# Will this change to a Trainium2 kernel pass its check?

The kernel runs 3 model parts in a row (internvit, dcn, santa) on the 8 cores of one Trainium2 chip. It is written with Tile and Bass and kept as a source tree under src/, which a build step joins into one file. The check builds it, runs it in the instruction-level simulator with the race detector on, and compares the outputs with a reference. The source before the change passes.

## The change

~~~diff
--- a/src/dcn/flow.py
+++ b/src/dcn/flow.py
@@ -10,10 +10,11 @@
     env.exchange.scatter(sb["dcn_hid1r"][:], sb["dcn_hid1"][:])
 def branches(env):
     ring, norm = env.banks.ring("dcn"), Norm(env, env.banks.ring("dcn_small"))
-    env.stream.enter("dcn_cross1", depth=8, behind="third left", upto="sa_wdown_1")
+    env.stream.enter("dcn_cross1", depth=8, behind="third left")
     rest.cross1(env, ring, norm)
     rest.deep2(env, ring, norm)
-    env.stream.enter("dcn_deep2", depth=8, after=["dcn_hid2s"], upto="sa_wdown_3")
+    env.exchange.leave()
+    env.stream.enter("dcn_deep2", depth=8, after=["dcn_hid2s"], upto="sa_wdown_4")
     norm.inverse()
     return ring, norm
 def last(env, ring, norm):
@@ -21,5 +22,5 @@
     y0 = results.FirstHalfOfY0(env)
     y0.turn()
     y0.copy(0)
-    return y0, rest.deep3(env, ring, {3: [lambda: results.turn_second_half_of_y0(env)]})
+    return y0, rest.deep3(env, ring, {3: [lambda: results.rows_of_y0s_second_half(env)]})
 
--- a/src/internvit/back.py
+++ b/src/internvit/back.py
@@ -28,7 +28,6 @@
     finish.total(env, 0, env.banks.ring("iv_small"))
     env.exchange.gather(env.sb["dcn_xT"][:], env.sb["iv_yT0"][:], "R p c t -> S p R c t")
     mlp.down(env, 1, banks)
-    send_part(env, 1)
     warm.keep(env, banks[2], 2, env.sb["iv_hid1_0"][:])
 def finish_second(env):
     finish.total(env, 1, env.banks.ring("y0_1"))
--- a/src/internvit/plan.py
+++ b/src/internvit/plan.py
@@ -60,8 +60,8 @@
     out += halves("iv_h2all", [128, 8, 8, 64], BF16, ("iv_values", "iv_proj1"), up)
     for m in range(4):
         out += [Buf(f"iv_hid{b}_{m}", [128, 512], BF16, up[b], down[b]) for b in (0, 1)]
-    out += halves("iv_part", [128, 8, 8, 64], BF16, down, ("iv_up1", "dcn_cross1"))
-    out += halves("iv_recv", [128, 8, 512], BF16, ("iv_proj1", "iv_up1"), finish)
+    out += halves("iv_part", [128, 8, 8, 64], BF16, down, ("iv_up1", "dcn_deep2"))
+    out += halves("iv_recv", [128, 8, 512], BF16, ("iv_proj1", "dcn_cross1"), finish)
     out += [Buf("iv_yT0", [128, 8, 64], BF16, "iv_finish0", "dcn_cross1"), Buf("iv_yT1", [128, 8, 64], BF16, "iv_finish1", "dcn_deep3")]
     return out
 
--- a/src/results.py
+++ b/src/results.py
@@ -33,11 +33,12 @@
         env.nc.gpsimd.memset(env.sb[yT][:, :, PAIR:], 0.0)
 def turn_y1(env):
     copy_twice(env, Y1, Y1.turn(env, env.banks.ring("y1"), env.sb["dcn_y1"]), env.nc.scalar.copy)
-def turn_second_half_of_y0(env):
+def rows_of_y0s_second_half(env):
     copy_twice(env, Y0[1], Y0[1].turn(env, env.banks.ring("y0_1"), [env.sb["iv_yT1"]]), env.nc.scalar.copy)
-def send_second_half_of_y0(env):
+    send(env, Y0[1])
+def send_y1(env):
     env.nc.gpsimd.keepalive_nop([env.nc.gpsimd.lower_ap(env.sb["sa_hall"][:])])
-    send(env, Y0[1])
+    send(env, Y1)
 def send(env, rows):
     env.exchange.send_to_zero(rows.slots(env), rows.whole(env), rows.mine(env))
 def store_y1(env):
--- a/src/santa/flow.py
+++ b/src/santa/flow.py
@@ -25,12 +25,13 @@
     results.turn_y1(env)
     y0.turn()
     y0.copy(3)
-    results.send_second_half_of_y0(env)
     y0.store([(results.Y0[1], env.outs[0], CUTS[1])], ["sa_hall"])
     results.clear_y2(env)
-def perceptron(env):
+    return statistics
+def perceptron(env, statistics):
     sb, banks = env.sb, env.banks.ids("sa_up")
-    results.send(env, results.Y1)
+    statistics.send()
+    results.send_y1(env)
     warm.keep(env, env.banks.ids("sa_warm")[0], 2, sb["sa_wup_0"][:, 0, 0:512])
     spread = norm.Spread(env)
     spread.combine()
--- a/src/santa/norm.py
+++ b/src/santa/norm.py
@@ -29,7 +29,8 @@
             self.nc.tensor.matmul(out, self.weights, self.sb["sa_sq"][:, m, :], start=m == 0, stop=m == HALF - 1)
         for i, ps in enumerate((self.means, self.squares)):
             self.nc.scalar.copy(stats[:, i, :], ps[0:1].rearrange("p s t -> p (s t)"))
-        self.env.exchange.gather(self.sb["sa_statsr"][:], stats[:], "R p k t -> S p R k t")
+    def send(self):
+        self.env.exchange.gather(self.sb["sa_statsr"][:], self.sb["sa_stats"][:], "R p k t -> S p R k t")
 class Spread:
     def __init__(self, env):
         self.env, self.nc, self.sb = env, env.nc, env.sb
--- a/src/santa/plan.py
+++ b/src/santa/plan.py
@@ -16,7 +16,7 @@
         Buf("sa_c", [128, 8, 48], BF16, "sa_norm", "sa_norm"),
         Buf("sa_sq", [128, 8, 48], BF16, "sa_norm", "sa_norm"),
         Buf("sa_stats", [1, 2, 48], F32, "sa_norm", "sa_finish"),
-        Buf("sa_statsr", [1, 8, 2, 48], F32, "dcn_cross1", "sa_up"),
+        Buf("sa_statsr", [1, 8, 2, 48], F32, "sa_norm", "sa_up"),
         Buf("sa_scratch", [1, 2, 4, 48], F32, "sa_up", "sa_up"),
         Buf("sa_rows", [1, 2, 4, 48], F32, "sa_up", "sa_up"),
         Buf("sa_rows_parts", [1, 2, 2, 4, 48], BF16, "sa_up", "sa_up"),
--- a/src/schedule.py
+++ b/src/schedule.py
@@ -57,14 +57,15 @@
         front.attention(env, units, steps, folds)
     with meet([sb[n][:] for n in ("iv_h2all1", "iv_recv0")], 2, "second"):
         back.first_half(env)
-    with meet([sb[n][:] for n in ("dcn_xT", "iv_recv1", "dcn_hid1r", "dcn_x1r")], 4, "third"):
+    with meet([sb[n][:] for n in ("dcn_xT", "dcn_x1r", "dcn_hid1r")], 3, "third"):
         back.second_half(env)
         dcn_flow.columns(env)
     env.order.mark("third left", env.exchange.left)
-    with meet([sb[n][:] for n in ("dcn_statsr", "dcn_hid2s", "sa_hall", "sa_statsr", results.Y0[1].name)], 6, "fourth"):
+    with meet([sb[n][:] for n in ("iv_recv1", "dcn_statsr", "dcn_hid2s", results.Y0[1].name, "sa_hall")], 6, "fourth"):
+        back.send_part(env, 1)
         ring, norm = dcn_flow.branches(env)
         back.finish_second(env)
-        sa_flow.tokens(env, norm, *dcn_flow.last(env, ring, norm))
-    with meet([sb[n][:] for n in (results.Y1.name, "sa_recv0", "sa_recv1", results.Y2[0].name)], 5, "fifth"):
-        sa_flow.perceptron(env)
+        statistics = sa_flow.tokens(env, norm, *dcn_flow.last(env, ring, norm))
+    with meet([sb[n][:] for n in ("sa_statsr", results.Y1.name, "sa_recv0", "sa_recv1", results.Y2[0].name)], 6, "fifth"):
+        sa_flow.perceptron(env, statistics)
 
~~~

## Review

The diff adds env.exchange.leave() in src/dcn/flow.py, lowers the third meet to 3 and raises the fifth to 6. This grep starts from those names: where are meet, leave, left, enter, gather and send_to_zero defined, and which lines call them across src?

~~~text
$ grep -rnE 'meet\(|leave\(|\.left|def left|enter\(|gather\(|scatter\(|send_to_zero\(|class Exchange|class Order|def mark' src
src/internvit/proj.py:36:    def center(self):
src/internvit/norm_in.py:16:def center(env, t, engine="dve"):
src/internvit/norm_in.py:30:            center(env, t - 1, "act")
src/internvit/norm_in.py:32:    center(env, 3)
src/internvit/norm_in.py:37:        center(env, t - 1)
src/internvit/norm_in.py:39:    center(env, 7)
src/internvit/front.py:10:    def center(self):
src/internvit/front.py:12:        self.norm.center()
src/internvit/front.py:16:        self.env.exchange.gather(sb[f"iv_h2all{half}"][:], sb[f"iv_h2{half}"][:], "R p c t -> S p R c t")
src/internvit/front.py:65:    env.exchange.scatter(sb[f"iv_mixr{half}"][:], sb["iv_mixT"][:, half])
src/internvit/front.py:67:        env.stream.enter("iv_attend0", depth=8, after=["iv_mixr0"], upto="dcn_wd3_7")
src/internvit/front.py:69:        env.stream.enter("iv_up0", depth=8, after=["iv_h2all0", "iv_mixr1"], upto="sa_wup_7")
src/internvit/back.py:6:    env.exchange.scatter(env.sb[f"iv_recv{half}"][:], env.sb[f"iv_part{half}"][:].rearrange("p s n t -> p s (n t)"))
src/internvit/back.py:14:    second.center()
src/internvit/back.py:29:    env.exchange.gather(env.sb["dcn_xT"][:], env.sb["iv_yT0"][:], "R p c t -> S p R c t")
src/schedule.py:41:    env.stream.enter("load", depth=8, upto="dcn_wd2_7")
src/schedule.py:55:    with meet([sb[n][:] for n in ("iv_mixr0", "iv_mixr1", "iv_h2all0")], 3, "first"):
src/schedule.py:58:    with meet([sb[n][:] for n in ("iv_h2all1", "iv_recv0")], 2, "second"):
src/schedule.py:60:    with meet([sb[n][:] for n in ("dcn_xT", "iv_recv1", "dcn_hid1r", "dcn_x1r")], 4, "third"):
src/schedule.py:63:    env.order.mark("third left", env.exchange.left)
src/schedule.py:64:    with meet([sb[n][:] for n in ("dcn_statsr", "dcn_hid2s", "sa_hall", "sa_statsr", results.Y0[1].name)], 6, "fourth"):
src/schedule.py:68:    with meet([sb[n][:] for n in (results.Y1.name, "sa_recv0", "sa_recv1", results.Y2[0].name)], 5, "fifth"):
src/dcn/flow.py:8:    env.exchange.scatter(sb["dcn_x1r"][:], sb["dcn_x1"][:])
src/dcn/flow.py:10:    env.exchange.scatter(sb["dcn_hid1r"][:], sb["dcn_hid1"][:])
src/dcn/flow.py:13:    env.stream.enter("dcn_cross1", depth=8, behind="third left", upto="sa_wdown_1")
src/dcn/flow.py:16:    env.stream.enter("dcn_deep2", depth=8, after=["dcn_hid2s"], upto="sa_wdown_3")
src/common/stream.py:30:    def enter(self, stage, depth=1, behind=None, after=(), upto=None):
src/common/order.py:3:class Order:
src/common/order.py:6:    def mark(self, name, inst):
src/common/exchange.py:4:class Exchange:
src/common/exchange.py:6:        self.tc, self.cc, self.left = tc, None, None
src/common/exchange.py:14:                self.leave()
src/common/exchange.py:15:    def leave(self):
src/common/exchange.py:18:        self.left = self.cc.wait_inc(self.cc.sems[0], inc, acquire_for_writing=new, block_collective=True)
src/common/exchange.py:27:    def gather(self, out, mine, pattern="R p f -> S p R f"):
src/common/exchange.py:29:    def scatter(self, out, mine, pattern="R p S f -> S p R f"):
src/common/exchange.py:41:    def send_to_zero(self, slots, whole, mine):
src/results.py:42:    env.exchange.send_to_zero(rows.slots(env), rows.whole(env), rows.mine(env))
src/santa/norm.py:32:        self.env.exchange.gather(self.sb["sa_statsr"][:], stats[:], "R p k t -> S p R k t")
src/santa/flow.py:13:    env.exchange.gather(env.sb["sa_hall"][:], env.sb["sa_x"][:], "R p c t -> S p R c t")
(43 lines in all)
~~~

The grep answered: leave is at src/common/exchange.py:15, left is set at line 18, and gather, scatter and send_to_zero follow in that file. What does meet wait for, does a second leave() pass harmlessly, and what do the sends increment?

~~~text
$ cat -n src/common/exchange.py | sed -n '1,60p'
1	from contextlib import contextmanager
2	from src.common.rank import CORES, GROUP
3	from src.common.routes import Route, arms
4	class Exchange:
5	    def __init__(self, tc):
6	        self.tc, self.cc, self.left = tc, None, None
7	    @contextmanager
8	    def open(self, landing, transfers, stream):
9	        with self.tc.collective(replica_groups=GROUP, shared_outs=landing, sems=transfers + 1, stream=stream) as self.cc:
10	            self.used, self.sources, self.counted = 0, [], 0
11	            yield
12	            assert self.used == transfers, (self.used, transfers)
13	            if len(self.sources) > self.counted:
14	                self.leave()
15	    def leave(self):
16	        new, self.counted = self.sources[self.counted :], len(self.sources)
17	        inc = len(new) * self.tc.nc.gpsimd.remote_dma_broadcast_local_sem_inc
18	        self.left = self.cc.wait_inc(self.cc.sems[0], inc, acquire_for_writing=new, block_collective=True)
19	    def next_sem(self):
20	        self.used += 1
21	        return self.cc.sems[self.used]
22	    def _broadcast(self, out, mine, **form):
23	        sem = self.next_sem()
24	        inc = self.cc.remote_dma_broadcast_einops(out, mine, remote_sem=sem, local_sem=self.cc.sems[0], **form)
25	        self.sources.append(mine)
26	        self.cc.wait_inc(sem, inc, acquire=[out])
27	    def gather(self, out, mine, pattern="R p f -> S p R f"):
28	        self._broadcast(out, mine, repeat=pattern)
29	    def scatter(self, out, mine, pattern="R p S f -> S p R f"):
30	        self._broadcast(out, mine, rearrange=pattern)
31	    def swap(self, landing, mine, slots=False, ahead=None):
32	        sem, local = self.next_sem(), self.next_sem() if ahead is True else None
33	        for arm, rank in arms(self.tc):
34	            to, out = Route(arm, rank ^ 1), landing[:, rank % 2, :] if slots else landing
35	            self.cc.remote_dma(out, mine, remote_sem=sem, local_sem=local, pid=to.pid, routing_id=to.routing_id, dma_engine_mask=to.engines)
36	            self.cc.wait_inc(sem, Route(arm, rank, rank ^ 1).engines.bit_count(), acquire=[landing])
37	            if ahead not in (None, True):
38	                left, source = ahead
39	                self.cc.wait_inc(left, to.engines.bit_count(), acquire_for_writing=[source], block_collective=True)
40	        return local, mine
41	    def send_to_zero(self, slots, whole, mine):
42	        sem = self.next_sem()
43	        for arm, rank in arms(self.tc):
44	            to = Route(arm, 0)
45	            if rank:
46	                self.cc.remote_dma(slots[rank], mine, remote_sem=sem, pid=to.pid, routing_id=to.routing_id, dma_engine_mask=to.engines)
47	            else:
48	                arrivals = sum(Route(arm, 0, sender).engines.bit_count() for sender in range(1, CORES))
49	                self.cc.wait_inc(sem, arrivals, acquire=[whole])
~~~

The same grep showed the five meets at src/schedule.py:55 to 68 and the mark "third left" at line 63. In which order do the stages run there, and where is each stage named that the changed plans use as a first or last stage?

~~~text
$ cat -n src/schedule.py | sed -n '1,75p'
1	from contextlib import ExitStack
2	from src import results
3	from src.common import consts, vectors
4	from src.common.arena import Arena
5	from src.common.banks import Banks
6	from src.common.env import Env
7	from src.common.kinds import ENG, PSUM
8	from src.common.tables import LN_EXP
9	from src.dcn import config as dcn_config
10	from src.dcn import first as dcn_first
11	from src.dcn import flow as dcn_flow
12	from src.dcn import plan as dcn_plan
13	from src.dcn import weights as dcn_weights
14	from src.internvit import back, front, qkv
15	from src.internvit import config as iv_config
16	from src.internvit import plan as iv_plan
17	from src.internvit import weights as iv_weights
18	from src.santa import config as sa_config
19	from src.santa import flow as sa_flow
20	from src.santa import plan as sa_plan
21	from src.santa import weights as sa_weights
22	STAGES = ["load", "iv_norm", "iv_values", "iv_attend0", "iv_proj0", "iv_proj1", "iv_up0", "iv_down0"]
23	STAGES += ["iv_up1", "iv_finish0", "iv_down1", "dcn_first", "dcn_cross1", "dcn_deep2", "iv_finish1", "dcn_deep3", "dcn_join"]
24	STAGES += ["sa_norm", "sa_up", "sa_down", "sa_finish"]
25	def run(tc, ins, outs):
26	    with ExitStack() as stack:
27	        pool = stack.enter_context(tc.tile_pool(name="arena", bufs=1))
28	        psum = stack.enter_context(tc.tile_pool(name="banks", bufs=1, space=PSUM))
29	        weights = iv_weights.weights(ins) + dcn_weights.weights(ins) + sa_weights.weights(ins)
30	        bufs = consts.buffers(STAGES[0], STAGES[-1]) + vectors.buffers(STAGES[0], STAGES[-1])
31	        bufs += iv_plan.buffers() + dcn_plan.buffers() + sa_plan.buffers() + results.buffers()
32	        bufs += [b for w in weights for b in w.buffers()]
33	        env = Env(tc, ins, outs, Arena(pool, STAGES, bufs), Banks(psum, iv_plan.BANKS, dcn_plan.BANKS, sa_plan.BANKS))
34	        env.stream.add(iv_weights.first_loads(ins), weights)
35	        stack.enter_context(tc.manual_schedule(engines={ENG.PE, ENG.Activation, ENG.DVE, ENG.Pool, ENG.SP}))
36	        setup(env)
37	        layers(env)
38	def setup(env):
39	    env.tables.use(LN_EXP)
40	    env.rank.on(env.nc.scalar)
41	    env.stream.enter("load", depth=8, upto="dcn_wd2_7")
42	    iv_weights.early_vectors(env)
43	    qkv.prepare(env)
44	    for page, prefix, names in (
45	        (0, "internvit", iv_config.VECTORS),
46	        (0, "dcn", dcn_config.VECTORS),
47	        (1, "dcn", dcn_config.MORE_VECTORS),
48	        (1, "santa", sa_config.VECTORS),
49	    ):
50	        for v in names:
51	            env.vectors.load(page, f"{prefix}_{v}", env.ins[f"{prefix}_{v}"][:], env.nc.gpsimd)
52	def layers(env):
53	    sb, meet = env.sb, env.exchange.open
54	    units, steps = front.keys_and_values(env)
55	    with meet([sb[n][:] for n in ("iv_mixr0", "iv_mixr1", "iv_h2all0")], 3, "first"):
56	        folds = [lambda: dcn_first.fold(env, "dcn_wd1"), lambda: dcn_first.fold(env, "dcn_wc0"), lambda: dcn_first.bias_plus_one(env)]
57	        front.attention(env, units, steps, folds)
58	    with meet([sb[n][:] for n in ("iv_h2all1", "iv_recv0")], 2, "second"):
59	        back.first_half(env)
60	    with meet([sb[n][:] for n in ("dcn_xT", "iv_recv1", "dcn_hid1r", "dcn_x1r")], 4, "third"):
61	        back.second_half(env)
62	        dcn_flow.columns(env)
63	    env.order.mark("third left", env.exchange.left)
64	    with meet([sb[n][:] for n in ("dcn_statsr", "dcn_hid2s", "sa_hall", "sa_statsr", results.Y0[1].name)], 6, "fourth"):
65	        ring, norm = dcn_flow.branches(env)
66	        back.finish_second(env)
67	        sa_flow.tokens(env, norm, *dcn_flow.last(env, ring, norm))
68	    with meet([sb[n][:] for n in (results.Y1.name, "sa_recv0", "sa_recv1", results.Y2[0].name)], 5, "fifth"):
69	        sa_flow.perceptron(env)
~~~

src/schedule.py:22-24 gave the stage order, and src/common/exchange.py:15-18 showed leave() waiting on sems[0] for the uncounted sources and releasing them. Open hazards: iv_part1 and weights sharing bytes, the sems[0] count, sa_hall's life in the fifth meet, Pool blocking. What do depth, behind, after and upto mean in Stream.enter (src/common/stream.py:30)?

~~~text
$ cat -n src/common/stream.py | sed -n '1,80p'
1	from collections import Counter
2	from src.common.arena import Buf
3	from src.common.kinds import BF16
4	RING = 8
5	class Weight:
6	    def __init__(self, name, w, need, last, per=1, early="load", folded=None):
7	        self.name, self.w, self.per = name, w, per
8	        self.k, self.n = w.shape
9	        self.early, self.need, self.last, self.folded = early, need, last, folded
10	    def buffers(self):
11	        n, shape, whole = self.k // 128 // self.per, [128, self.per, self.n], (self.last, self.need)
12	        ends = [(self.folded, self.folded) if self.folded and 2 * i >= n else whole for i in range(n)]
13	        return [Buf(f"{self.name}_{i}", shape, BF16, None, *ends[i], self.early) for i in range(n)]
14	    def loads(self):
15	        rows = 128 * self.per
16	        for i in range(self.k // rows):
17	            yield f"{self.name}_{i}", self.w[i * rows : (i + 1) * rows, :].rearrange("(c p) n -> p c n", p=128)
18	class Stream:
19	    def __init__(self, env):
20	        self.env = env
21	        self.sems = [env.tc.alloc_semaphore(f"stream{i}") for i in range(RING)]
22	        self.turn = 0
23	        self.waiting, self.per = [], {}
24	    def add(self, first, weights):
25	        self.per = {w.name: w.per for w in weights}
26	        self.waiting = first + [load for w in weights for load in w.loads()]
27	    def chunk(self, name, c):
28	        per = self.per[name]
29	        return self.env.sb[f"{name}_{c // per}"][:, c % per, :]
30	    def enter(self, stage, depth=1, behind=None, after=(), upto=None):
31	        plan, names = self.env.sb.plan, [name for name, _ in self.waiting]
32	        n = next((i for i, name in enumerate(names) if name == upto or plan.at[plan.born[name]] > plan.at[stage]), len(names))
33	        now, self.waiting = self.waiting[:n], self.waiting[n:]
34	        if now:
35	            self.issue([(self.env.sb[name][:], src) for name, src in now], depth, behind, [self.env.sb[n][:] for n in after], f"stream_{now[0][0]}")
36	    def issue(self, loads, depth, behind, after, name):
37	        nc, counts, flying, done = self.env.nc, Counter(), [], {}
38	        with self.env.tc.tile_critical(name=name, done=done) as section:
39	            if behind:
40	                self.env.order.hold(section, behind)
41	            if after:
42	                nc.sync.keepalive_nop([nc.sync.lower_ap(ap) for ap in after])
43	            for out, src in loads:
44	                if len(flying) >= depth:
45	                    nc.sync.wait_ge(*flying[-depth])
46	                sem = self.sems[self.turn % RING]
47	                self.turn += 1
48	                counts[sem.num] += 16
49	                flying.append((sem, counts[sem.num]))
50	                nc.sync.dma_start(out=out, in_=src).then_inc(sem, 16)
51	                done[flying[-1]] = [out, *after]
52	                after = []
~~~

src/common/stream.py:32 cuts the stream at upto (itself excluded) or at the first weight born after the named stage, so without upto only birth stops dcn_cross1's loads; lines 39-42 hold the section. How does the arena imported at stream.py:2 choose births and offsets, and when do two tiles share bytes?

~~~text
$ cat -n src/common/arena.py | sed -n '1,80p'
1	import random
2	from src.common.kinds import size_of
3	ALIGN = 64
4	SMALL = 2048
5	PROLOGUE = 3
6	LIMIT = 207 * 1024
7	class Buf:
8	    def __init__(self, name, shape, dtype, first, last, need=None, early=None):
9	        self.name, self.shape, self.dtype, self.first, self.last = name, list(shape), dtype, first, last
10	        self.need, self.early = need, early
11	    def bytes(self):
12	        n = size_of(self.dtype)
13	        for d in self.shape[1:]:
14	            n *= d
15	        return -(-n // ALIGN) * ALIGN
16	class Plan:
17	    def __init__(self, bufs, stages, seed):
18	        self.at = {s: i for i, s in enumerate(stages)}
19	        self.stages = stages
20	        self.placed, self.offset, self.born = [], {}, {}
21	        fixed, rng = [b for b in bufs if b.first is not None], random.Random(seed)
22	        rng.shuffle(fixed)
23	        weight = {b.name: b.bytes() * rng.uniform(1, 8) for b in fixed}
24	        fixed.sort(key=lambda b: (self.at[b.last] < PROLOGUE, -weight[b.name]))
25	        fits = all(self.put(b, self.at[b.first]) for b in fixed)
26	        born, self.lateness = 0, 0 if fits else float("inf")
27	        for b in bufs if fits else ():
28	            if b.first is None:
29	                tries = range(max(born, self.at[b.early]), self.at[b.need] + 1)
30	                born = next((s for s in tries if self.put(b, s)), len(stages))
31	                self.lateness += born * b.bytes() if born < len(stages) else float("inf")
32	    def put(self, b, born):
33	        last, n = self.at[b.last], b.bytes()
34	        assert born <= last, b.name
35	        busy = sorted((o, o + m) for o, m, lo, hi in self.placed if lo <= last and born <= hi)
36	        gaps, end = [], 0
37	        for o, e in busy + [(LIMIT, LIMIT)]:
38	            if o - end >= n:
39	                gaps.append((end, o))
40	            end = max(end, e)
41	        if not gaps:
42	            return False
43	        small = n < SMALL and b.first is not None
44	        spot = gaps[-1][1] - n if small else gaps[0][0] if b.first is None else min(gaps, key=lambda g: g[1] - g[0])[0]
45	        self.placed.append((spot, n, born, last))
46	        self.offset[b.name], self.born[b.name] = spot, self.stages[born]
47	        return True
48	def best_plan(bufs, stages, tries=200):
49	    plan = min((Plan(bufs, stages, seed) for seed in range(tries)), key=lambda p: p.lateness)
50	    assert plan.lateness < float("inf"), "arena: no plan fits"
51	    return plan
52	class Arena:
53	    def __init__(self, pool, stages, bufs):
54	        self.pool = pool
55	        self.bufs = {b.name: b for b in bufs}
56	        assert len(self.bufs) == len(bufs), "two buffers of one name"
57	        self.plan = best_plan(bufs, stages)
58	        self.tiles = {}
59	    def __getitem__(self, name):
60	        if name not in self.tiles:
61	            b = self.bufs[name]
62	            self.tiles[name] = self.pool.tile(b.shape, b.dtype, name=name, tag=name, offset=self.plan.offset[name])
63	        return self.tiles[name]
~~~

src/common/arena.py:35 counts as busy only the buffers whose stage intervals meet the new one's, so disjoint intervals can share bytes, and lines 59-63 allocate a tile at its first mention. So iv_part1's bytes can be reborn from iv_finish1 on. The diff moves the sends in src/results.py: which buffers do Y0[1] and Y1 use, for which stages, and what guards their sources?

~~~text
$ cat -n src/results.py | sed -n '1,75p'
1	from src.common.kinds import ENG
2	from src.common.routes import arms
3	from src.common.rows import PairedRows, Rows, SplitRows
4	from src.common.tokens import CUTS
5	from src.santa.config import PAIR
6	Y0 = (PairedRows("y0_0", 1024), PairedRows("y0_1", 1024))
7	Y1, Y2 = SplitRows("y1", 1024), (Rows("y2", 0, 512), Rows("y2", 64, 512))
8	def buffers():
9	    out = [Y0[0].landing("iv_finish1", "sa_finish"), Y0[1].landing("dcn_cross1", "sa_finish"), Y0[1].own("iv_finish1", "sa_up")]
10	    for rows in (Y1, Y2[0]):
11	        out += [rows.landing("sa_norm", "sa_finish"), rows.own("sa_norm", "sa_finish")]
12	    return out
13	def copy_twice(env, rows, ps, first):
14	    first(rows.mine(env), ps)
15	    env.nc.vector.tensor_copy(rows.slots(env)[0], ps)
16	class FirstHalfOfY0:
17	    def __init__(self, env):
18	        self.env, self.ring, self.turned = env, env.banks.ring("y0_0"), []
19	    def turn(self):
20	        q, xT = len(self.turned), self.env.sb["dcn_xT"]
21	        self.turned.append(Y0[0].turn(self.env, self.ring, [xT[:, 2 * q + d] for d in (0, 1)]))
22	    def copy(self, q):
23	        self.env.nc.scalar.copy(self.env.sb["y0_0"][:, q, :], self.turned[q])
24	    def store(self, others, after):
25	        for _, rank in arms(self.env.tc, (ENG.SP,)):
26	            if rank == 0:
27	                self.env.nc.sync.keepalive_nop([self.env.nc.sync.lower_ap(self.env.sb[n][:]) for n in after])
28	                Y0[0].store(self.env, self.env.outs[0], CUTS[0])
29	                for rows, out, cuts in others:
30	                    rows.store(self.env, out, cuts)
31	def clear_y2(env):
32	    for yT in ("sa_yT0", "sa_yT1"):
33	        env.nc.gpsimd.memset(env.sb[yT][:, :, PAIR:], 0.0)
34	def turn_y1(env):
35	    copy_twice(env, Y1, Y1.turn(env, env.banks.ring("y1"), env.sb["dcn_y1"]), env.nc.scalar.copy)
36	def turn_second_half_of_y0(env):
37	    copy_twice(env, Y0[1], Y0[1].turn(env, env.banks.ring("y0_1"), [env.sb["iv_yT1"]]), env.nc.scalar.copy)
38	def send_second_half_of_y0(env):
39	    env.nc.gpsimd.keepalive_nop([env.nc.gpsimd.lower_ap(env.sb["sa_hall"][:])])
40	    send(env, Y0[1])
41	def send(env, rows):
42	    env.exchange.send_to_zero(rows.slots(env), rows.whole(env), rows.mine(env))
43	def store_y1(env):
44	    for _, rank in arms(env.tc, (ENG.SP,)):
45	        if rank == 0:
46	            Y1.store(env, env.outs[1], CUTS[0])
47	def send_y2(env, half):
48	    rows = Y2[half]
49	    copy_twice(env, rows, rows.turn(env, env.banks.ring("y2"), env.sb[f"sa_yT{half}"]), env.nc.vector.tensor_copy)
50	    send(env, rows)
51	def store_y2(env):
52	    for _, rank in arms(env.tc, (ENG.SP, ENG.Activation)):
53	        for i, rows in enumerate(Y2 if rank == 0 else ()):
54	            rows.store(env, env.outs[2], i, PAIR, (env.nc.sync, env.nc.scalar))
~~~

src/results.py:9 keeps Y0[1].own from iv_finish1 to sa_up, and line 11 keeps Y1's from sa_norm to sa_finish; line 39 held the old send behind sa_hall. src/dcn/flow.py in the diff enters the stream for dcn_cross1 and dcn_deep2: which buffers does dcn_plan (src/schedule.py:12) end or begin near dcn_cross1 and dcn_deep2, beside iv_part1 and iv_recv1?

~~~text
$ cat -n src/dcn/plan.py | sed -n '8,60p'
8	        Buf("dcn_own", [128, 2, 8, 64], BF16, "dcn_first", "dcn_first"),
9	        Buf("dcn_hid1", [128, 8, 256], BF16, "dcn_first", "dcn_cross1"),
10	        Buf("dcn_hid1r", [128, 8, 256], BF16, "iv_up1", "dcn_deep2"),
11	        Buf("dcn_x1", [128, 8, 256], BF16, "dcn_first", "dcn_cross1"),
12	        Buf("dcn_x1r", [128, 8, 256], BF16, "iv_up1", "dcn_cross1"),
13	        Buf("dcn_pair", [128, 8, 2, 64], BF16, "dcn_first", "dcn_cross1"),
14	        Buf("dcn_x1own", [128, 8, 128], BF16, "dcn_cross1", "dcn_cross1"),
15	        Buf("dcn_z", [128, 4, 128], F32, "dcn_cross1", "dcn_cross1"),
16	        Buf("dcn_x2", [128, 4, 128], BF16, "dcn_cross1", "dcn_cross1"),
17	        Buf("dcn_pivot", [128, 128], F32, "dcn_cross1", "sa_norm"),
18	        Buf("dcn_x1p", [128, 4, 128], F32, "dcn_cross1", "dcn_cross1"),
19	        Buf("dcn_c", [128, 8, 128], BF16, "dcn_cross1", "sa_norm"),
20	        Buf("dcn_sq", [128, 8, 128], BF16, "dcn_cross1", "dcn_deep2"),
21	        Buf("dcn_ss", [128, 128], F32, "dcn_deep2", "dcn_deep2"),
22	        Buf("dcn_stats", [128, 2, 128], F32, "dcn_deep2", "sa_norm"),
23	        Buf("dcn_statsr", [128, 2, 128], F32, "dcn_cross1", "sa_norm"),
24	        Buf("dcn_hid2", [128, 512], BF16, "dcn_deep2", "sa_norm"),
25	        Buf("dcn_hid2s", [128, 2, 512], BF16, "dcn_cross1", "dcn_deep3"),
26	        Buf("dcn_scratch", [128, 2, 128], F32, "iv_finish1", "sa_norm"),
27	        Buf("dcn_total", [128, 128], F32, "iv_finish1", "sa_norm"),
28	        Buf("dcn_inv", [128, 128], F32, "iv_finish1", "sa_norm"),
29	        Buf("dcn_t", [128, 8, 128], F32, "iv_finish1", "sa_norm"),
30	        Buf("dcn_u", [128, 8, 128], F32, "iv_finish1", "sa_norm"),
31	        Buf("dcn_y1", [128, 8, 128], BF16, "dcn_join", "sa_finish"),
32	    ]
~~~

src/dcn/plan.py:26-30 starts dcn_scratch, dcn_total, dcn_inv, dcn_t and dcn_u at iv_finish1, the first stage after iv_part1 now ends. Starting from those names and sa_hall, sa_statsr and swap: which lines touch them, and does one touch an iv_finish1 buffer ahead of the new leave()?

~~~text
$ grep -rnE 'dcn_(scratch|total|inv|t|u)"|"sa_hall"|sa_statsr|sa_stats"|exchange\.swap|def (deep2|cross1|deep3|inverse|sums|square|total|second_half|add|send)\(|iv_part|iv_recv|stream\.enter\("sa|y0_0|upto="sa_|"sa_c"|sa_sq"' src
src/internvit/mlp.py:28:    part, groups = sb[f"iv_part{half}"], []
src/internvit/front.py:13:    def send(self):
src/internvit/front.py:69:        env.stream.enter("iv_up0", depth=8, after=["iv_h2all0", "iv_mixr1"], upto="sa_wup_7")
src/internvit/plan.py:14:    "y0_0": (0, 1, 2, 3),
src/internvit/plan.py:63:    out += halves("iv_part", [128, 8, 8, 64], BF16, down, ("iv_up1", "dcn_cross1"))
src/internvit/plan.py:64:    out += halves("iv_recv", [128, 8, 512], BF16, ("iv_proj1", "iv_up1"), finish)
src/internvit/finish.py:5:def total(env, half, ring):
src/internvit/finish.py:7:    pairs = [(env.consts.identity[:], env.sb[f"iv_recv{half}"][:, r, :]) for r in range(8)]
src/internvit/back.py:6:    env.exchange.scatter(env.sb[f"iv_recv{half}"][:], env.sb[f"iv_part{half}"][:].rearrange("p s n t -> p s (n t)"))
src/internvit/back.py:24:def second_half(env):
src/schedule.py:58:    with meet([sb[n][:] for n in ("iv_h2all1", "iv_recv0")], 2, "second"):
src/schedule.py:60:    with meet([sb[n][:] for n in ("dcn_xT", "iv_recv1", "dcn_hid1r", "dcn_x1r")], 4, "third"):
src/schedule.py:64:    with meet([sb[n][:] for n in ("dcn_statsr", "dcn_hid2s", "sa_hall", "sa_statsr", results.Y0[1].name)], 6, "fourth"):
src/dcn/norm.py:35:    def square(self, chunks):
src/dcn/norm.py:48:        return self.env.exchange.swap(sb["dcn_statsr"][:], stats[:], ahead=True)
src/dcn/norm.py:55:    def inverse(self):
src/dcn/norm.py:56:        sb, total = self.sb, self.sb["dcn_total"][:]
src/dcn/norm.py:58:        halves.combine(self.env, sb["dcn_inv"][:], total, scratch, mine, other, EPS)
src/dcn/norm.py:61:        sb, t, u = self.sb, self.sb["dcn_t"][:], self.sb["dcn_u"][:]
src/dcn/norm.py:62:        self.nc.vector.tensor_mul(u, repeat(sb["dcn_total"][:], 1, MINE), self.env.vectors.spread("dcn_g_n", 2 * OWN))
src/dcn/norm.py:64:        self.nc.vector.tensor_mul(u, t, repeat(sb["dcn_inv"][:], 1, MINE))
src/dcn/norm.py:66:        u, y1 = (sides(self.sb[name][:])[:, chunks, :, tokens] for name in ("dcn_u", "dcn_y1"))
src/dcn/flow.py:13:    env.stream.enter("dcn_cross1", depth=8, behind="third left", upto="sa_wdown_1")
src/dcn/flow.py:16:    env.stream.enter("dcn_deep2", depth=8, after=["dcn_hid2s"], upto="sa_wdown_3")
src/dcn/plan.py:26:        Buf("dcn_scratch", [128, 2, 128], F32, "iv_finish1", "sa_norm"),
src/dcn/plan.py:27:        Buf("dcn_total", [128, 128], F32, "iv_finish1", "sa_norm"),
src/dcn/plan.py:28:        Buf("dcn_inv", [128, 128], F32, "iv_finish1", "sa_norm"),
src/dcn/plan.py:29:        Buf("dcn_t", [128, 8, 128], F32, "iv_finish1", "sa_norm"),
src/dcn/plan.py:30:        Buf("dcn_u", [128, 8, 128], F32, "iv_finish1", "sa_norm"),
src/dcn/rest.py:11:def cross1(env, ring, norm):
src/dcn/rest.py:27:def deep2(env, ring, norm):
src/dcn/rest.py:37:    env.exchange.swap(env.sb["dcn_hid2s"][:], hid2, slots=True, ahead=ahead)
src/dcn/rest.py:38:def deep3(env, ring, between):
src/common/stream.py:24:    def add(self, first, weights):
src/common/softmax.py:10:def inverse(env, out, sums, scratch):
src/results.py:6:Y0 = (PairedRows("y0_0", 1024), PairedRows("y0_1", 1024))
src/results.py:18:        self.env, self.ring, self.turned = env, env.banks.ring("y0_0"), []
src/results.py:23:        self.env.nc.scalar.copy(self.env.sb["y0_0"][:, q, :], self.turned[q])
src/results.py:39:    env.nc.gpsimd.keepalive_nop([env.nc.gpsimd.lower_ap(env.sb["sa_hall"][:])])
src/results.py:41:def send(env, rows):
(56 lines in all)
~~~

The grep put dcn_total and dcn_inv under inverse() from src/dcn/norm.py:55 and dcn_t and dcn_u at lines 61-66, while its cut list did not show dcn_scratch's use or sa_hall's plan line. Does deep2 (src/dcn/rest.py:27-37) touch an iv_finish1 buffer before the new leave(), and what do the two swaps wait for?

~~~text
$ cat -n src/dcn/rest.py | sed -n '1,60p'
1	from src.common.kinds import ACT, ds
2	from src.common.matmul import accumulate
3	from src.common.tokens import OWN
4	PAIR = 2 * OWN
5	def chunk(env, out, weight, x, biases, m):
6	    cols = slice(m * 128, (m + 1) * 128)
7	    pairs = [(env.stream.chunk(weight, c)[:, cols], part) for c, part in enumerate(x)]
8	    accumulate(env.nc, out, pairs + [env.vectors.bias_pair(b, m, PAIR) for b in biases])
9	def arrived(env, name):
10	    return [env.sb[name][:, r, 128 * j : 128 * j + 128] for r in range(8) for j in (0, 1)]
11	def cross1(env, ring, norm):
12	    nc, sb = env.nc, env.sb
13	    at = (env.rank.on(nc.vector) % 2) * 4
14	    nc.vector.tensor_copy(sb["dcn_x1own"][:].rearrange("p (r j) t -> p r (j t)", j=2), sb["dcn_x1r"][:, ds(at, 4), :])
15	    for chunks in (slice(0, 4), slice(4, 6), slice(6, 8)):
16	        ps = ring.next([128, chunks.stop - chunks.start, PAIR])
17	        for m in range(chunks.start, chunks.stop):
18	            chunk(env, ps[:, m - chunks.start, :], "dcn_wc1", arrived(env, "dcn_x1r"), ["dcn_b_c1"], m)
19	        if chunks.start == 0:
20	            norm.first(ps)
21	            continue
22	        if chunks.start == 4:
23	            norm.pivot()
24	        norm.rest(ps, chunks)
25	        if chunks.start == 4:
26	            norm.center_first()
27	def deep2(env, ring, norm):
28	    ps, hid2 = ring.next([128, 4, PAIR]), env.sb["dcn_hid2"][:]
29	    for m in range(4):
30	        chunk(env, ps[:, m, :], "dcn_wd2", arrived(env, "dcn_hid1r"), ["dcn_b_d2"], m)
31	        if m == 0:
32	            ahead = norm.statistics()
33	            norm.gain()
34	    env.nc.scalar.activation(hid2, ps[:].rearrange("p m t -> p (m t)"), ACT.Relu)
35	    own = ds(env.rank.on(env.nc.vector) % 2, 1)
36	    env.nc.vector.tensor_copy(env.sb["dcn_hid2s"][:, own, :].rearrange("p o n -> p (o n)"), hid2)
37	    env.exchange.swap(env.sb["dcn_hid2s"][:], hid2, slots=True, ahead=ahead)
38	def deep3(env, ring, between):
39	    x = [env.sb["dcn_hid2s"][:, c // 4, c % 4 * PAIR : (c % 4 + 1) * PAIR] for c in range(8)]
40	    deep = []
41	    for m in range(8):
42	        if m % 4 == 0:
43	            deep.append(ring.next([128, 4, PAIR]))
44	        chunk(env, deep[-1][:, m % 4, :], "dcn_wd3", x, ["dcn_b_d3", "dcn_b_n"], m)
45	        for work in between.get(m, []):
46	            work()
47	    return deep
~~~

src/dcn/rest.py:33 showed norm.gain() running ahead of leave(), its body unread; the second swap waits for the first's local semaphore (lines 32 and 37). Which buffers do gain and inverse use, where do sa_hall and sa_statsr begin and end, who reads them, and which banks has y0_1?

~~~text
$ grep -rnE 'sa_hall|sa_stat|dcn_g_n|dcn_c"|dcn_scratch|def gain|def statistics|mul\(.*(sb|self)|"y0_1"|"sa_x"|"sa_recv|f"sa_recv|ALL_HALL|^finish|^down|finish, down|down =|finish =|def (landing|own)|Buf\(self|Buf\(f"\{self' src
src/internvit/proj.py:9:    nc.vector.tensor_mul(sb["iv_lsb_a"][:], vec.cols("internvit_ls_a"), vec.cols("internvit_b_o"))
src/internvit/proj.py:10:    nc.vector.tensor_mul(sb["iv_lsb_m"][:], vec.cols("internvit_ls_m"), vec.cols("internvit_b_down"))
src/internvit/mlp.py:15:            self.env.nc.tensor.matmul(self.ps[m][:], lhsT, h2[:, :, c, :], start=c == 0, stop=c == CHUNKS - 1)
src/internvit/plan.py:15:    "y0_1": (7,),
src/internvit/plan.py:50:    proj, up, down, finish = (("iv_proj0", "iv_proj1"), ("iv_up0", "iv_up1"), ("iv_down0", "iv_down1"), ("iv_finish0", "iv_finish1"))
src/internvit/weights.py:22:def own_rows(env):
src/internvit/scores.py:29:            self.nc.tensor.matmul(ps[:, i, :], self.sb[f"iv_max{UNITS[u][1]}"][:, i, :], self.env.consts.identity[:], start=True, stop=True)
src/internvit/scores.py:48:        self.nc.tensor.matmul(self.acc[u][:], lhsT, self.sb[f"iv_pt{tick % 4}"][:], start=t == 0, stop=t == 7)
src/internvit/back.py:34:    finish.total(env, 1, env.banks.ring("y0_1"))
src/schedule.py:64:    with meet([sb[n][:] for n in ("dcn_statsr", "dcn_hid2s", "sa_hall", "sa_statsr", results.Y0[1].name)], 6, "fourth"):
src/schedule.py:68:    with meet([sb[n][:] for n in (results.Y1.name, "sa_recv0", "sa_recv1", results.Y2[0].name)], 5, "fifth"):
src/dcn/first.py:8:def own_columns(env):
src/dcn/norm.py:14:        self.c, self.sq = self.sb["dcn_c"], self.sb["dcn_sq"]
src/dcn/norm.py:17:        self.nc.vector.tensor_mul(z, ps[:], self.sb["dcn_pair"][:, chunks].rearrange("p m s t -> p m (s t)"))
src/dcn/norm.py:25:            nc.tensor.matmul(out, self.env.consts.mean[FIRST * 128][:], sb["dcn_x2"][:, m, :], start=m == 0, stop=m == FIRST - 1)
src/dcn/norm.py:37:    def statistics(self):
src/dcn/norm.py:43:            nc.tensor.matmul(mean, weights, self.c[:, m, :], start=m == FIRST, stop=m == MINE - 1)
src/dcn/norm.py:51:            self.nc.tensor.matmul(self.squares[:], weights, self.sq[:, m, :], start=m == 0, stop=m == MINE - 1)
src/dcn/norm.py:52:    def gain(self):
src/dcn/norm.py:53:        g = self.env.vectors.spread("dcn_g_n", 2 * OWN)
src/dcn/norm.py:54:        self.nc.vector.tensor_mul(self.c[:], self.c[:], g)
src/dcn/norm.py:62:        self.nc.vector.tensor_mul(u, repeat(sb["dcn_total"][:], 1, MINE), self.env.vectors.spread("dcn_g_n", 2 * OWN))
src/dcn/norm.py:64:        self.nc.vector.tensor_mul(u, t, repeat(sb["dcn_inv"][:], 1, MINE))
src/dcn/config.py:5:PAIRED = {"dcn_w_c1": 1, "dcn_b_c1": 0, "dcn_w_d2": 1, "dcn_b_d2": 0, "dcn_w_d3": 1, "dcn_b_d3": 0, "dcn_g_n": 0, "dcn_b_n": 0}
src/dcn/plan.py:19:        Buf("dcn_c", [128, 8, 128], BF16, "dcn_cross1", "sa_norm"),
src/dcn/plan.py:26:        Buf("dcn_scratch", [128, 2, 128], F32, "iv_finish1", "sa_norm"),
src/common/stream.py:13:        return [Buf(f"{self.name}_{i}", shape, BF16, None, *ends[i], self.early) for i in range(n)]
src/common/rows.py:10:    def landing(self, first, last):
src/common/rows.py:11:        return Buf(self.name, [P, CORES, self.width], BF16, first, last)
src/common/rows.py:12:    def own(self, first, last):
src/common/rows.py:13:        return Buf(f"{self.name}_own", [P, self.width], BF16, first, last)
src/common/rows.py:35:    def landing(self, first, last):
src/common/rows.py:36:        return Buf(self.name, [P, CORES, self.width], BF16, first, last)
src/common/rows.py:37:    def own(self, first, last):
src/common/rows.py:38:        return Buf(f"{self.name}_own", [P, self.width], BF16, first, last)
src/common/rows.py:61:    def landing(self, first, last):
src/common/rows.py:62:        return Buf(self.name, [P, CORES // 2, self.width], BF16, first, last)
src/common/rows.py:63:    def own(self, first, last):
src/common/rows.py:64:        return Buf(f"{self.name}_own", [P // 2, self.width], BF16, first, last)
src/common/norms.py:24:            last = self.nc.tensor.matmul(self.ps[:, i, :], self.weights, x[:, c, :], start=c == 0, stop=c == self.chunks - 1)
(68 lines in all)
~~~

src/dcn/norm.py:52-54 closed gain: it rewrites the norm's own dcn_c, not iv_part1's successors; src/internvit/plan.py:15 gives y0_1 bank 7. The list was cut before src/santa. Until which stage do sa_hall, sa_stats and sa_statsr live, and what runs around their sends in the fourth and fifth meets?

~~~text
$ grep -rnE 'sa_hall|sa_stat|exchange|gpsimd|"sa_(recv|part|x|h|norm|yT|wup)|halves\(|stream|statistics|def |turn_y1|warm|send' src/santa
src/santa/norm.py:5:def tokens(env, chunks=slice(None)):
src/santa/norm.py:7:def prepare(env):
src/santa/norm.py:9:        env.nc.vector.tensor_copy(env.sb["sa_x"][:, :, PAIR + i], env.vectors.cols(f"santa_{name}"))
src/santa/norm.py:10:def gain(env, chunks):
src/santa/norm.py:12:    out = env.sb["sa_x"][:, chunks, 0:PAIR].rearrange("p m (s t) -> p m s t", s=2)
src/santa/norm.py:15:    def __init__(self, env, ring):
src/santa/norm.py:19:    def mean(self):
src/santa/norm.py:25:    def variance(self):
src/santa/norm.py:26:        stats = self.sb["sa_stats"]
src/santa/norm.py:32:        self.env.exchange.gather(self.sb["sa_statsr"][:], stats[:], "R p k t -> S p R k t")
src/santa/norm.py:34:    def __init__(self, env):
src/santa/norm.py:37:    def combine(self):
src/santa/norm.py:38:        mine, other = (self.sb["sa_statsr"][:, h::2].rearrange("p q k t -> p k q t") for h in (0, 1))
src/santa/norm.py:43:    def spread(self, ring):
src/santa/flow.py:2:from src.common import warm
src/santa/flow.py:7:def tokens(env, dcn, y0, deep):
src/santa/flow.py:13:    env.exchange.gather(env.sb["sa_hall"][:], env.sb["sa_x"][:], "R p c t -> S p R c t")
src/santa/flow.py:14:    env.stream.enter("sa_norm", depth=8, after=["sa_hall"])
src/santa/flow.py:15:    statistics = norm.Statistics(env, env.banks.ring("sa_small"))
src/santa/flow.py:16:    statistics.mean()
src/santa/flow.py:21:    statistics.variance()
src/santa/flow.py:25:    results.turn_y1(env)
src/santa/flow.py:28:    results.send_second_half_of_y0(env)
src/santa/flow.py:29:    y0.store([(results.Y0[1], env.outs[0], CUTS[1])], ["sa_hall"])
src/santa/flow.py:31:def perceptron(env):
src/santa/flow.py:33:    results.send(env, results.Y1)
src/santa/flow.py:34:    warm.keep(env, env.banks.ids("sa_warm")[0], 2, sb["sa_wup_0"][:, 0, 0:512])
src/santa/flow.py:45:        env.exchange.scatter(sb[f"sa_recv{half}"][:], sb[f"sa_part{half}"][:].rearrange("p s n t -> p s (n t)"))
src/santa/flow.py:46:    warm.keep(env, env.banks.ids("sa_warm")[0], 8, sb["sa_wdown_0"][:, 0, 0:512])
src/santa/flow.py:50:        results.send_y2(env, half)
src/santa/flow.py:51:        warm.keep(env, env.banks.ids("sa_warm")[0], 5 * (1 - half), sb["sa_wdown_0"][:, 0, 0:512])
src/santa/mlp.py:9:    def __init__(self, env, m):
src/santa/mlp.py:11:        hall, cols = sb["sa_hall"], slice(m * 128, (m + 1) * 128)
src/santa/mlp.py:12:        self.pairs = [(env.stream.chunk("sa_wup", HALF * h + c)[:, cols], hall[:, h::2, c, :]) for h in (0, 1) for c in range(HALF)]
src/santa/mlp.py:13:        self.out, self.pre, self.coef = sb[f"sa_hid_{m}"][:], sb[f"sa_pre_{m}"][:], sb["sa_coef"][:, m]
src/santa/mlp.py:14:    def coefs(self, ps):
src/santa/mlp.py:18:    def center(self, ps):
src/santa/mlp.py:20:    def scale(self, ps):
src/santa/mlp.py:22:    def gelu(self, ps):
src/santa/mlp.py:25:    def __init__(self, env, banks):
(67 lines in all)
~~~

src/santa/mlp.py:11-12 reads sa_hall for the sa_wup products, so a perceptron read of it is ordinary; the cut list did not show the santa plan lines. Line 13 of src/santa/flow.py sends sa_x after the new leave(), on sems[0] again. Where does wait_inc wait, is its count cumulative, and what does block_collective block?

~~~text
$ grep -rnE 'block_collective|def wait_inc|acquire_for_writing|remote_dma_broadcast_local_sem_inc|_sem_(count|value|total|expected)s?\b|sem_incs?\b.*\+=' lib/concourse
(library or docs, not printed)
~~~

The grep answered in part: lib/concourse/tile.py near 746-802 makes a wait_inc with block_collective=True execute as a Pool wait on its semaphore, and later transfers of the same collective are not issued before the count is reached; whether counts accumulate was not shown. The plan line of sa_hall stayed unseen, and so did open_sends.py near 656. Does the check agree that the moved broadcast, early leave and later statistics are ordered?

## Verdict

1. The change sends iv_part1 in the fourth meet, adds leave() after deep2, sends Y0[1] during deep3 and moves the statistics to the fifth meet.
2. Memory: iv_part1 was released by the third meet's closing leave (exchange.py:13-18). It now lives through dcn_deep2, so dcn_scratch, dcn_t, dcn_u (dcn/plan.py:26-30) and the own rows of Y0[1] (results.py:9) can take its bytes from iv_finish1. Gain rewrites dcn_c (dcn/norm.py:52-54); inverse runs after leave(), which names iv_part1 for writing. Stream.enter stops at later births (stream.py:32), so dropping upto exposes no later bytes.
3. Count on sems[0]: swaps add no source (exchange.py:31-40), so leave() counts iv_part1 alone. The sa_x gather follows it (santa/flow.py:13), held by a Pool wait; the closing leave counts sa_x. Accumulation of counts was not read: open, likely safe.
4. Transfers: the third loses one, the fourth swaps sa_statsr for iv_recv1, the fifth gains one, as the diff's 3, 6 and 6 say.
5. sa_hall is still read by the perceptron (santa/mlp.py:11-12), so the moved keepalive likely reads a live tile. Its plan line was not seen.
6. Blocking: Y0[1] needs only earlier work, and in send_to_zero the arm of rank 0 alone calls wait_inc, without block_collective (exchange.py:43-49). A cycle is unlikely.
7. Still open: arena fit with iv_part1 longer, and the open-send rule. The weightiest risk, reuse of iv_part1, comes out ordered.

Forecast: passes.

## The check

~~~text
tile_stack_internvit_dcn_santa.py: 51 modules, 1697 lines
Relative error of output 0 in the simulator: 3.244e-03
Relative error of output 1 in the simulator: 5.148e-03
Relative error of output 2 in the simulator: 5.715e-03
1 passed
~~~

## What the pass rests on

The check passed, so the open points (accumulated count, arena fit, open-send rule) did no harm, though the pass does not show why. The new leave() in src/dcn/flow.py remains the likely support. From wait_inc at lib/concourse/tile.py:727: does the count accumulate, and what becomes of a source named in a wait only after its bytes are reused?

~~~text
$ cat -n lib/concourse/tile.py | sed -n '727,806p'
(library or docs, not printed)
~~~

lib/concourse/tile.py:737-751 answered in part: this core's later writes of the buffers named in a wait's acquire_for_writing, which the peers or its own local_sem= sends read, wait for it, and a blocking one is a Pool wait; its text says "gain", so counts likely add. The fate of a source named after reuse was not shown. When does a tile placed at an offset (src/common/arena.py:62) release its bytes to an overlapping one?

~~~text
$ grep -rnE 'overlap.*(tile|offset|release|slot)|(tile|offset|release|slot).*overlap|last (access|use|reader).*(release|slot|tile)|release.*(last|trac)' docs
(library or docs, not printed)
~~~

The grep answered by pointing to docs/trainium-docs/programming-models/02-tile.md:48, which says that tiles with offsets may overlap and that Tile still adds waits at a tile's first write. What does that first write wait for, and what happens to a later access through the older tile?

~~~text
$ cat -n docs/trainium-docs/programming-models/02-tile.md | sed -n '44,52p'
(library or docs, not printed)
~~~

02-tile.md:48 answered that a first write waits until older tiles written on those bytes have had their last use; a later access through the older tile was not described. Without the early leave(), iv_part1 is named again only by the closing leave() at src/common/exchange.py:13-14. Does the kernel then stop at the build, race, or pass?

The early leave() in src/dcn/flow.py waits on sems[0] for the broadcast of iv_part1 and gives that tile its last use ahead of the iv_finish1 buffers. Without it the closing leave() of the fourth meet names iv_part1 after the sa_x gather. A buffer born at iv_finish1 on the same bytes, likely dcn_t or dcn_u, must wait for that last use, while sa_x depends on the computation that such a buffer carries. The waits should form a cycle, which Tile's scheduler should refuse at the build.

~~~diff
--- a/src/dcn/flow.py
+++ b/src/dcn/flow.py
@@ -13,7 +13,6 @@
     env.stream.enter("dcn_cross1", depth=8, behind="third left")
     rest.cross1(env, ring, norm)
     rest.deep2(env, ring, norm)
-    env.exchange.leave()
     env.stream.enter("dcn_deep2", depth=8, after=["dcn_hid2s"], upto="sa_wdown_4")
     norm.inverse()
     return ring, norm
~~~

Deadlock at the build: Tile's scheduler likely reports a core waiting for a tile slot, because a buffer on iv_part1's bytes waits for the closing leave(), which itself waits behind the sa_x gather.

~~~text
tile_stack_internvit_dcn_santa.py: 51 modules, 1696 lines
E   concourse.bass_interp.DeadlockException: Deadlock detected!
E   Tile y0_0_4605 (needed by I-4606, InstTensorCopy from src/results.py:23) is waiting for a slot of tag 'y0_0' (without tag= or offset=, a tile's tag is its name) of pool 'arena' (bufs=1); live tiles on the bytes of that tag's free slots: iv_part1_1552.
E   Tile dcn_u_4584 (needed by I-4585, InstTensorTensor from src/dcn/norm.py:62) is waiting for a slot of tag 'dcn_u' (without tag= or offset=, a tile's tag is its name) of pool 'arena' (bufs=1); live tiles on the bytes of that tag's free slots: iv_part1_1552.
E   If tiles on the same bytes must be live at the same time, give one of them other bytes, for example with offset= or a larger ring window.
Core 0 deadlocked waiting for tile slot y0_0_4605 (space=SB, bytes=1048576, tag=Some("y0_0_arena_95")) in I-4606
Core 0 deadlocked waiting for tile slot dcn_u_4584 (space=SB, bytes=524288, tag=Some("dcn_u_arena_95")) in I-4585
(cores stuck: [0]; every core's waits and its program are in check.log)
1 failed
~~~

## Why

The early `leave()` in src/dcn/flow.py names iv_part1 for writing on `sems[0]` before `norm.inverse()` and deep3, so the fourth meet's closing `leave()` (src/common/exchange.py:13-18) no longer names it. With that line removed, Tile's scheduler refused the build: y0_0 (src/results.py:23) and dcn_u (src/dcn/norm.py:62), both planned from iv_finish1, waited for bytes on which iv_part1 was still live. The closing `leave()` stands after the sa_x gather, so a cycle through sa_x is likely, though the printed lines do not show one. The runs do not separate the blocking wait from the place of that last naming, nor test the moved sends one by one.

In both passing versions a `leave()` naming iv_part1 preceded the writes of y0_0 and dcn_u; the build failed where only the fourth meet's closing `leave()` named it.

Read before the verdict: src/common/exchange.py:1-60, src/schedule.py:1-75, src/common/stream.py:1-80, src/common/arena.py:1-80, src/results.py:1-75, src/dcn/plan.py:8-60, src/dcn/rest.py:1-60.
